# Will this change to a Trainium2 kernel pass its check?

The kernel runs 3 model parts in a row (glmedge, zamba, falcon3) on the 8 cores of one Trainium2 chip. It is written with Tile and Bass and kept as a source tree under src/, which a build step joins into one file. The check builds it, runs it in the instruction-level simulator with the race detector on, and compares the outputs with a reference. The source before the change passes.

## The change

~~~diff
--- a/src/common/vectors.py
+++ b/src/common/vectors.py
@@ -3,29 +3,29 @@
 PLAN = [
     ("rows", "const", 4864, [32, 128], BF16), ("vec", "const", 5120, [128, 32], F32), ("heads", "const", 5248, [128, 3, 8], BF16),
     ("gain", "const", 5312, [128, 16], BF16), ("gainf", "const", 5344, [128, 16], F32), ("wdt", "const", 5408, [128, 16, 8], BF16),
-    ("cosn", "const", 5664, [128, 3, 32], BF16), ("sinn", "const", 5856, [128, 3, 32], BF16), ("xown", "state", 12288, [128, 3, 256], BF16),
+    ("cosn", "const", 5664, [128, 3, 32], BF16), ("sinn", "const", 5856, [128, 3, 32], BF16),
 ]
 GM, ZA, GO, FA, COS, SIN, TAPS = 0, 2, 4, 8, 10, 11, 12
-SMALL = 16 * 12
+SMALL = 16 * 11
 def gain(k):
     k.sp.dma_start(out=k.t.gain[:], in_=k.ins["glmedge_g_a"].rearrange("(p k) -> p k", k=16)).then_inc(k.s.early, 16)
 def angles(k):
     for tile, name in ((k.t.cosn, "cos"), (k.t.sinn, "sin")):
         k.sp.dma_start(out=tile[:], in_=k.ins["glmedge_" + name].rearrange("(p b) i -> p b i", b=3)).then_inc(k.s.angles, 16)
+def taps(k):
+    pid, taps = k.act.partition_id(), k.ins["zamba_taps"]
+    rows = k.t.rows[TAPS:TAPS + 20, :]
+    k.act.dma_start(out=rows[0:16], in_=taps[:, bass.ds(pid * 512, 512)].rearrange("j (b c) -> b j c", b=4)).then_inc(k.s.small, 16)
+    pg = taps[:, 4096:4608].rearrange("j (i c) -> j i c", i=2)[:, :, bass.ds(pid // 2 * 64, 64)]
+    k.act.dma_start(out=rows[16:20].rearrange("j (i c) -> j i c", i=2), in_=pg).then_inc(k.s.small, 16)
 def load(k):
     t, ins = k.t, k.ins
     put = lambda out, source: k.sp.dma_start(out=out, in_=source).then_inc(k.s.small, 16)
-    put(t.xown[:], ins["glmedge_x"].rearrange("(b p) d -> p b d", p=128)[:, :, bass.ds(k.pid * 256, 256)])
     for row, n, name in ((GM, 2, "glmedge_g_m"), (ZA, 2, "zamba_g_a"), (GO, 4, "zamba_g_o"), (FA, 2, "falcon3_g_a")):
         put(t.rows[row:row + n, :], ins[name].rearrange("(m p) -> m p", p=128))
     yield
     put(t.rows[COS:COS + 1, :], ins["falcon3_cos"][:, :])
     put(t.rows[SIN:SIN + 1, :], ins["falcon3_sin"][:, :])
-    taps, pair = ins["zamba_taps"], k.pid // 2
-    put(t.rows[TAPS:TAPS + 16, :], taps[:, bass.ds(k.pid * 512, 512)].rearrange("j (b c) -> b j c", b=4))
-    pg = taps[:, 4096:4608].rearrange("j (i c) -> j i c", i=2)[:, :, bass.ds(pair * 64, 64)]
-    put(t.rows[TAPS + 16:TAPS + 20, :].rearrange("j (i c) -> j i c", i=2), pg)
-    yield
     for i, name in enumerate(("dt_bias", "a_log", "skip")):
         put(t.heads[:, i, :], ins["zamba_" + name][:].unsqueeze(0).to_broadcast([128, 8]))
     yield
--- a/src/glmedge/order.py
+++ b/src/glmedge/order.py
@@ -32,11 +32,13 @@
     qkv.project(k, 2, qkv.Q0)
     attention.mix(k, 0)
     prep.own(k)
-    attend(k, 1)
+    attention.scores(k, 1)
     qkv.project(k, 2, qkv.Q1)
+    attention.exponents(k, 1)
     qkv.values(k, 2)
+    attention.divide(k, 1)
+    qkv.rotate(k, 2)
     attention.transpose(k, 1)
-    qkv.rotate(k, 2)
     attention.mix(k, 1)
     attend(k, 2)
     oproj.project(k, 0)
--- a/src/glmedge/prep.py
+++ b/src/glmedge/prep.py
@@ -1,3 +1,4 @@
+import concourse.bass as bass
 from src.common import consts, norm, vectors
 from src.common.types import AF, BF16, OP
 from src.glmedge import config
@@ -57,7 +58,7 @@
     k.pe.wait_ge(s.small, vectors.SMALL)
     for m in range(2):
         for b in range(3):
-            k.pe.transpose(half[:, m * 384 + b * 128:m * 384 + (b + 1) * 128], t.xown[:, b, m * 128:(m + 1) * 128], t.ident[:])
+            k.pe.transpose(half[:, m * 384 + b * 128:m * 384 + (b + 1) * 128], t.x[:, b, bass.ds(k.own * 256 + m * 128, 128)], t.ident[:])
     vectors.turn(k, half[:, 768:800])
     k.act.wait_ge(s.vec_pe, 1)
     k.act.copy(t.vec[:], half[:, 768:800]).then_inc(s.own_act, 1)
--- a/src/schedule.py
+++ b/src/schedule.py
@@ -19,13 +19,16 @@
     prep.fetch(k, 1)
     stream.emit(k, [kv])
     prep.fetch(k, 2)
-    k.pid = k.sp.partition_id()
     stream.emit(k, [q])
     vectors.angles(k)
     small = vectors.load(k)
-    for load in (o, gate, up):
+    for load in (o, gate):
         stream.emit(k, [load])
         next(small)
+    stream.emit(k, [up])
+    vectors.taps(k)
+    k.own = k.pe.partition_id()
+    k.pid = k.sp.partition_id()
     for layer_loads in (zloads.pair, loads.late, vectors.steps, zloads.early, floads.keys, zloads.last, floads.loads, floads.last):
         stream.emit(k, layer_loads(k))
     k.act.preload_act_table_set(norm.TABLE)
~~~

## Review

The diff reorders the loads in src/schedule.py, moves the tap loads to the act queue and reads k.own on the tensor engine. From the schedule hunk, this look asks what src/schedule.py issues before and after the moved lines.

~~~text
$ cat -n src/schedule.py | sed -n '1,70p'
1	from src.common import consts, exchange, norm, outputs, stream, vectors
2	from src.common.kernel import Kernel
3	from src.glmedge import down, loads, prep
4	from src.glmedge import order as glmedge
5	from src.falcon3 import attend, final, keys, tokens
6	from src.falcon3 import loads as floads
7	from src.falcon3 import oproj as foproj
8	from src.falcon3 import qkv as fqkv
9	from src.zamba import conv, dt, gate, link, project, scan
10	from src.zamba import loads as zloads
11	from src.zamba import oproj as zoproj
12	from src.zamba import prep as zprep
13	FRONT, REAR = (0, 1), (2, 3)
14	def start(k):
15	    kv, q = loads.first(k)
16	    o, gate, up = loads.early(k)
17	    prep.fetch(k, 0)
18	    vectors.gain(k)
19	    prep.fetch(k, 1)
20	    stream.emit(k, [kv])
21	    prep.fetch(k, 2)
22	    k.pid = k.sp.partition_id()
23	    stream.emit(k, [q])
24	    vectors.angles(k)
25	    small = vectors.load(k)
26	    for load in (o, gate, up):
27	        stream.emit(k, [load])
28	        next(small)
29	    for layer_loads in (zloads.pair, loads.late, vectors.steps, zloads.early, floads.keys, zloads.last, floads.loads, floads.last):
30	        stream.emit(k, layer_loads(k))
31	    k.act.preload_act_table_set(norm.TABLE)
32	    exchange.enter(k)
33	    consts.emit(k)
34	    prep.gain(k)
35	def zamba_front(k):
36	    project.statistics(k, 0)
37	    project.project(k, 0, 0)
38	    down.hand_over(k, 1)
39	    project.project(k, 0, 1)
40	    dt.project(k, 0)
41	    project.spread(k, 0)
42	    project.scale(k, 0)
43	    project.gate(k, 0, 0)
44	    down.add(k, 2)
45	    down.tell(k)
46	    project.gate(k, 0, 1)
47	    down.hand_over(k, 2)
48	    for b in range(2):
49	        down.store(k, b)
50	    project.statistics(k, 1)
51	    for part in range(2):
52	        project.project(k, 1, part)
53	    dt.project(k, 1)
54	    project.spread(k, 1)
55	    project.scale(k, 1)
56	    zprep.factors(k)
57	    project.gate_scale(k, 0)
58	    for part in range(2):
59	        project.gate(k, 1, part)
60	    project.statistics(k, 2)
61	    for part in range(2):
62	        project.project(k, 2, part)
63	    dt.project(k, 2)
64	    dt.softplus(k)
65	    project.spread(k, 2)
66	    project.scale(k, 2)
67	    project.gate_scale(k, 1)
68	    down.store(k, 2)
69	    dt.run(k)
70	    for i in range(4):
~~~

Lines 22 to 30 of src/schedule.py show that the old loop called next(small) three times around o, gate and up, and the diff leaves two calls. From the vectors hunk, this look asks how many loads and yields vectors.load holds.

~~~text
$ cat -n src/common/vectors.py | sed -n '1,70p'
1	import concourse.bass as bass
2	from src.common.types import BF16, F32
3	PLAN = [
4	    ("rows", "const", 4864, [32, 128], BF16), ("vec", "const", 5120, [128, 32], F32), ("heads", "const", 5248, [128, 3, 8], BF16),
5	    ("gain", "const", 5312, [128, 16], BF16), ("gainf", "const", 5344, [128, 16], F32), ("wdt", "const", 5408, [128, 16, 8], BF16),
6	    ("cosn", "const", 5664, [128, 3, 32], BF16), ("sinn", "const", 5856, [128, 3, 32], BF16), ("xown", "state", 12288, [128, 3, 256], BF16),
7	]
8	GM, ZA, GO, FA, COS, SIN, TAPS = 0, 2, 4, 8, 10, 11, 12
9	SMALL = 16 * 12
10	def gain(k):
11	    k.sp.dma_start(out=k.t.gain[:], in_=k.ins["glmedge_g_a"].rearrange("(p k) -> p k", k=16)).then_inc(k.s.early, 16)
12	def angles(k):
13	    for tile, name in ((k.t.cosn, "cos"), (k.t.sinn, "sin")):
14	        k.sp.dma_start(out=tile[:], in_=k.ins["glmedge_" + name].rearrange("(p b) i -> p b i", b=3)).then_inc(k.s.angles, 16)
15	def load(k):
16	    t, ins = k.t, k.ins
17	    put = lambda out, source: k.sp.dma_start(out=out, in_=source).then_inc(k.s.small, 16)
18	    put(t.xown[:], ins["glmedge_x"].rearrange("(b p) d -> p b d", p=128)[:, :, bass.ds(k.pid * 256, 256)])
19	    for row, n, name in ((GM, 2, "glmedge_g_m"), (ZA, 2, "zamba_g_a"), (GO, 4, "zamba_g_o"), (FA, 2, "falcon3_g_a")):
20	        put(t.rows[row:row + n, :], ins[name].rearrange("(m p) -> m p", p=128))
21	    yield
22	    put(t.rows[COS:COS + 1, :], ins["falcon3_cos"][:, :])
23	    put(t.rows[SIN:SIN + 1, :], ins["falcon3_sin"][:, :])
24	    taps, pair = ins["zamba_taps"], k.pid // 2
25	    put(t.rows[TAPS:TAPS + 16, :], taps[:, bass.ds(k.pid * 512, 512)].rearrange("j (b c) -> b j c", b=4))
26	    pg = taps[:, 4096:4608].rearrange("j (i c) -> j i c", i=2)[:, :, bass.ds(pair * 64, 64)]
27	    put(t.rows[TAPS + 16:TAPS + 20, :].rearrange("j (i c) -> j i c", i=2), pg)
28	    yield
29	    for i, name in enumerate(("dt_bias", "a_log", "skip")):
30	        put(t.heads[:, i, :], ins["zamba_" + name][:].unsqueeze(0).to_broadcast([128, 8]))
31	    yield
32	def steps(k):
33	    k.sp.dma_start(out=k.t.wdt[:], in_=k.ins["zamba_w_dt"].rearrange("(k p) c -> p k c", p=128)).then_inc(k.s.steps, 16)
34	    return []
35	def turn(k, half):
36	    k.pe.wait_ge(k.s.small, SMALL)
37	    k.pe.transpose(half, k.t.rows[:], k.t.ident[0:32, 0:32]).then_inc(k.s.vec_pe, 1)
~~~

The diff removes xown, moves SMALL from 16 times 12 to 16 times 11 and introduces k.own. This look asks for every use over src of xown, of the small semaphore and SMALL, of k.pid and k.own, and of partition_id.

~~~text
$ grep -rnE 'xown|\.small|SMALL|k\.pid|k\.own|partition_id|"x"|t\.x\b|"own|taps' src
src/schedule.py:22:    k.pid = k.sp.partition_id()
src/common/vectors.py:6:    ("cosn", "const", 5664, [128, 3, 32], BF16), ("sinn", "const", 5856, [128, 3, 32], BF16), ("xown", "state", 12288, [128, 3, 256], BF16),
src/common/vectors.py:9:SMALL = 16 * 12
src/common/vectors.py:17:    put = lambda out, source: k.sp.dma_start(out=out, in_=source).then_inc(k.s.small, 16)
src/common/vectors.py:18:    put(t.xown[:], ins["glmedge_x"].rearrange("(b p) d -> p b d", p=128)[:, :, bass.ds(k.pid * 256, 256)])
src/common/vectors.py:24:    taps, pair = ins["zamba_taps"], k.pid // 2
src/common/vectors.py:25:    put(t.rows[TAPS:TAPS + 16, :], taps[:, bass.ds(k.pid * 512, 512)].rearrange("j (b c) -> b j c", b=4))
src/common/vectors.py:26:    pg = taps[:, 4096:4608].rearrange("j (i c) -> j i c", i=2)[:, :, bass.ds(pair * 64, 64)]
src/common/vectors.py:36:    k.pe.wait_ge(k.s.small, SMALL)
src/zamba/loads.py:11:    u, group = k.ins["zamba_w_u"].rearrange("(k p) c -> p k c", p=128), k.pid // 2
src/zamba/loads.py:17:    return _halves(k, plan.V, u[:, :, bass.ds(k.pid * 512, 512)], ((s.qkv_pe, 3), (s.ffn_pe, 6))) + _halves(k, plan.Z, z, (None, None))
src/glmedge/plan.py:3:    ("x", "gather", 12384, [128, 3, 2048], BF16), ("xg", "gather", 24768, [128, 16, 384], BF16),
src/glmedge/prep.py:7:    k.sp.dma_start(out=k.t.x[:, b, :], in_=k.ins["glmedge_x"][b * 128:(b + 1) * 128, :]).then_inc(sem, 16)
src/glmedge/prep.py:19:    chunks = t.x[:, b, :].rearrange("p (q k) -> p q k", k=16)
src/glmedge/prep.py:37:    k.act.activation(k.t.junk[:], k.t.x[:, b, :], AF.Square, accum_out=k.t.ss[:, b:b + 1]).then_inc(k.s.stat_act, 1)
src/glmedge/prep.py:57:    k.pe.wait_ge(s.small, vectors.SMALL)
src/glmedge/prep.py:60:            k.pe.transpose(half[:, m * 384 + b * 128:m * 384 + (b + 1) * 128], t.xown[:, b, m * 128:(m + 1) * 128], t.ident[:])
~~~

The counts close: four puts, then cos, sin and three heads make nine, plus two taps make the eleven that SMALL now names, and two yields meet two next calls. No xown use remains after the diff, which also replaces the one on prep.py line 60. This look asks what orders the x loads of prep.py line 7 before the tensor engine transposes.

~~~text
$ cat -n src/glmedge/prep.py | sed -n '1,80p'
1	from src.common import consts, norm, vectors
2	from src.common.types import AF, BF16, OP
3	from src.glmedge import config
4	BANKS = (0, 1, 6, 7)
5	def fetch(k, b):
6	    sem = (k.s.x0, k.s.x1, k.s.x2)[b]
7	    k.sp.dma_start(out=k.t.x[:, b, :], in_=k.ins["glmedge_x"][b * 128:(b + 1) * 128, :]).then_inc(sem, 16)
8	def gain(k):
9	    t, s = k.t, k.s
10	    k.dve.wait_ge(s.early, 16)
11	    k.dve.tensor_copy(t.gainf[:], t.gain[:]).then_inc(s.tab_dve, 1)
12	def double(k):
13	    t, s = k.t, k.s
14	    k.dve.wait_ge(s.angles, 32)
15	    for to, of in ((t.cosd, t.cosn), (t.sind, t.sinn)):
16	        k.dve.tensor_copy(to[:, :, 0:64].rearrange("p b (i two) -> p b i two", two=2), of[:].unsqueeze(3).to_broadcast([128, 3, 32, 2])).then_inc(s.tab_dve, 1)
17	def transpose(k, b):
18	    t, s = k.t, k.s
19	    chunks = t.x[:, b, :].rearrange("p (q k) -> p q k", k=16)
20	    if b == 0:
21	        k.pe.wait_ge(s.const_dve, consts.IDENT)
22	        k.dve.wait_ge(s.tab_dve, 1)
23	    k.pe.wait_ge((s.x0, s.x1, s.x2)[b], 16)
24	    for g in range(4):
25	        n, half = 4 * b + g, k.bank[BANKS[g]][:].bitcast(BF16)
26	        if n >= 4:
27	            k.pe.wait_ge(s.prep_dve, n - 3)
28	        for i in range(4):
29	            last = k.pe.transpose(half[:, i * 128:(i + 1) * 128], chunks[:, :, 4 * g + i], t.ident[:])
30	        last.then_inc(s.prep_pe, 1)
31	        k.dve.wait_ge(s.prep_pe, n + 1)
32	        k.dve.tensor_tensor(out=t.xg[:, 4 * g:4 * g + 4, b * 128:(b + 1) * 128], in0=half[:, 0:512].rearrange("p (i t) -> p i t", i=4),
33	                            in1=t.gainf[:, 4 * g:4 * g + 4].unsqueeze(2).to_broadcast([128, 4, 128]), op=OP.mult).then_inc(s.prep_dve, 1)
34	def statistics(k, b):
35	    k.act.wait_ge((k.s.x0, k.s.x1, k.s.x2)[b], 16)
36	    k.act.wait_ge(k.s.stat_act, b)
37	    k.act.activation(k.t.junk[:], k.t.x[:, b, :], AF.Square, accum_out=k.t.ss[:, b:b + 1]).then_inc(k.s.stat_act, 1)
38	    k.act.wait_ge(k.s.stat_act, b + 1)
39	    k.act.wait_ge(k.s.const_dve, consts.IDENT)
40	    norm.root(k, slice(b, b + 1), config.FEATURES, config.EPS, 2 * b)
41	def scale_tables(k):
42	    k.dve.wait_ge(k.s.tab_act, 1)
43	    k.dve.wait_ge(k.s.bc_act, 3)
44	    rows = k.t.bc[:, 0:3, :].rearrange("p b t -> p (b t)").unsqueeze(1).to_broadcast([128, 2, 384])
45	    k.dve.tensor_tensor(out=k.t.tables[:], in0=k.t.tables[:], in1=rows, op=OP.mult).then_inc(k.s.tab_dve, 1)
46	def turn_tables(k):
47	    t, s, half = k.t, k.s, k.bank[4][:].bitcast(BF16)
48	    k.pe.wait_ge(s.tab_dve, 3)
49	    for i, of in enumerate((t.cosd, t.sind)):
50	        for b in range(3):
51	            last = k.pe.transpose(half[:, (3 * i + b) * 128:(3 * i + b + 1) * 128], of[:, b, :], t.ident[:])
52	    last.then_inc(s.tab_pe, 1)
53	    k.act.wait_ge(s.tab_pe, 1)
54	    k.act.copy(t.tables[:].rearrange("p i (q b) -> p i b q", b=3), half[:, 0:768].rearrange("p (i b q) -> p i b q", i=2, b=3)).then_inc(s.tab_act, 1)
55	def own(k):
56	    t, s, half = k.t, k.s, k.bank[5][:].bitcast(BF16)
57	    k.pe.wait_ge(s.small, vectors.SMALL)
58	    for m in range(2):
59	        for b in range(3):
60	            k.pe.transpose(half[:, m * 384 + b * 128:m * 384 + (b + 1) * 128], t.xown[:, b, m * 128:(m + 1) * 128], t.ident[:])
61	    vectors.turn(k, half[:, 768:800])
62	    k.act.wait_ge(s.vec_pe, 1)
63	    k.act.copy(t.vec[:], half[:, 768:800]).then_inc(s.own_act, 1)
64	    k.act.copy(t.xT[:], half[:, 0:768].rearrange("p (m t) -> p m t", m=2)).then_inc(s.own_act, 1)
65	    k.pool.wait_ge(s.own_act, 2)
66	    for m in range(2):
67	        k.pool.tensor_scalar(out=t.xTg[:, m, :], in0=t.xT[:, m, :], scalar1=t.vec[:, vectors.GM + m:vectors.GM + m + 1], scalar2=None, op0=OP.mult).then_inc(s.own_pool, 1)
~~~

The grep showed t.x declared on line 3 of src/glmedge/plan.py in the gather pool at 12384, next to xg, and prep.own now reads x late. This look asks which other tiles of that plan claim the bytes of x, which start at 12384.

~~~text
$ cat -n src/glmedge/plan.py | sed -n '1,50p'
1	from src.common.types import BF16, F32
2	PLAN = [
3	    ("x", "gather", 12384, [128, 3, 2048], BF16), ("xg", "gather", 24768, [128, 16, 384], BF16),
4	    ("xT", "state", 0, [128, 2, 384], BF16), ("xTg", "state", 1536, [128, 2, 384], F32), ("x1", "state", 4608, [128, 2, 384], F32),
5	    ("x2", "state", 7680, [128, 2, 384], BF16), ("hid", "message", 12928, [128, 6, 384], BF16),
6	    ("p", "keys", 0, [128, 6, 384], BF16), ("pT", "keys", 4608, [128, 2, 3, 384], BF16), ("junk", "keys", 9216, [128, 2048], BF16),
7	    ("cosd", "keys", 13312, [128, 3, 128], BF16), ("sind", "keys", 14080, [128, 3, 128], BF16), ("stat", "keys", 14848, [128, 4, 6], F32),
8	    ("tables", "scratch", 0, [128, 2, 384], F32), ("raw", "scratch", 3072, [128, 2, 3, 128], BF16),
9	    ("ra", "scratch", 5632, [128, 3, 128], F32), ("rb", "scratch", 7168, [128, 3, 128], F32), ("rot", "scratch", 8704, [128, 3, 384], BF16),
10	    ("v", "scratch", 11008, [128, 3, 128], BF16),
11	    ("gs", "scratch", 0, [128, 2, 384], F32), ("us", "scratch", 3072, [128, 2, 384], F32), ("silu", "scratch", 6144, [128, 2, 384], F32),
12	    ("sq", "scratch", 11776, [128, 2, 2, 128], BF16),
13	]
14	WKV, WQ, WO, WGU, WD = 0, 1, 2, (3, 6), (9, 10, 0)
15	FULL_WD = (32, 32, 64)
~~~

The order hunk splits attend(k, 1) into scores, exponents and divide and moves qkv.rotate before attention.transpose. This look asks for the full order in src/glmedge/order.py, above all what runs between the x readers and prep.own.

~~~text
$ cat -n src/glmedge/order.py | sed -n '1,70p'
1	from src.common import clock, norm
2	from src.glmedge import attention, down, ffn, oproj, prep, qkv
3	from src.zamba import prep as zprep
4	FRONT, REAR = (0, 1), (2, 3)
5	def emit(k):
6	    clock.keep(k, 24, 7)
7	    for b in range(2):
8	        prep.transpose(k, b)
9	        prep.statistics(k, b)
10	    qkv.project(k, 0, qkv.K)
11	    qkv.project(k, 0, qkv.V)
12	    prep.transpose(k, 2)
13	    prep.statistics(k, 2)
14	    qkv.project(k, 1, qkv.K)
15	    qkv.project(k, 1, qkv.V)
16	    qkv.project(k, 0, qkv.Q0)
17	    qkv.project(k, 0, qkv.Q1)
18	    prep.double(k)
19	    prep.turn_tables(k)
20	    norm.spread(k, 0, 5, 6, 3)
21	    prep.scale_tables(k)
22	    qkv.values(k, 0)
23	    qkv.project(k, 1, qkv.Q0)
24	    qkv.rotate(k, 0)
25	    qkv.project(k, 1, qkv.Q1)
26	    qkv.values(k, 1)
27	    qkv.project(k, 2, qkv.K)
28	    attend(k, 0)
29	    qkv.project(k, 2, qkv.V)
30	    qkv.rotate(k, 1)
31	    attention.transpose(k, 0)
32	    qkv.project(k, 2, qkv.Q0)
33	    attention.mix(k, 0)
34	    prep.own(k)
35	    attend(k, 1)
36	    qkv.project(k, 2, qkv.Q1)
37	    qkv.values(k, 2)
38	    attention.transpose(k, 1)
39	    qkv.rotate(k, 2)
40	    attention.mix(k, 1)
41	    attend(k, 2)
42	    oproj.project(k, 0)
43	    oproj.residual(k, 0)
44	    attention.transpose(k, 2)
45	    oproj.hand_over(k, 0)
46	    attention.mix(k, 2)
47	    for b in (1, 2):
48	        oproj.project(k, b)
49	        oproj.residual(k, b)
50	        oproj.hand_over(k, b)
51	    oproj.tell(k)
52	    feed(k, 0)
53	    feed(k, 1)
54	    feed(k, 2)
55	    feed(k, 3)
56	    feed(k, 4)
57	    down.project(k, 0, FRONT + REAR)
58	    feed(k, 5)
59	    zprep.emit(k)
60	    down.project(k, 1, FRONT + REAR)
61	    down.add(k, 0)
62	    down.project(k, 2, (0,))
63	    down.hand_over(k, 0)
64	    down.project(k, 2, (1, 2, 3))
65	    down.add(k, 1)
66	def attend(k, b):
67	    attention.scores(k, b)
68	    attention.exponents(k, b)
69	    attention.divide(k, b)
70	def feed(k, f):
~~~

The order hunk keeps attention.scores, exponents, divide, transpose and mix in their order for block 1 but places the qkv calls differently among them. This look asks for the tiles, waits and increments inside each of these functions of src/glmedge/attention.py.

~~~text
$ cat -n src/glmedge/attention.py | sed -n '1,80p'
1	from src.common import consts, exchange, softmax
2	from src.common.types import BF16
3	from src.glmedge import config
4	def scores(k, b):
5	    t, s, n = k.t, k.s, (b + 1) * 128
6	    if b == 0:
7	        k.pe.wait_ge(s.const_pool, consts.MASKS)
8	        k.pe.wait_ge(s.prep_dve, 12)
9	    k.pe.wait_ge(s.qkv_dve, 3 * b + 3)
10	    for h in range(2):
11	        ps, u = k.bank[6 + h], 2 * b + h
12	        if b > 0:
13	            k.pe.wait_ge(s.att_act, u - 1)
14	        k.pe.matmul(ps[:, :n], t.rot[:, 1 + h, b * 128:(b + 1) * 128], t.rot[:, 0, :n], start=True, stop=False)
15	        k.pe.matmul(ps[:, n - 128:n], t.ident[:], t.mask[:], start=False, stop=True).then_inc(s.att_pe, 1)
16	def exponents(k, b):
17	    t, s, n, two = k.t, k.s, (b + 1) * 128, slice(2 * b, 2 * b + 2)
18	    k.dve.wait_ge(s.att_pe, 2 * b + 2)
19	    softmax.shift(k, k.psum[:, 6:8, 0:n], [t.stat[:, i, two] for i in range(4)], config.SCALE, s.att_max, 2 * b)
20	    k.act.wait_ge(s.att_max, 2 * b + 2)
21	    for u in (2 * b, 2 * b + 1):
22	        softmax.exponent(k, t.p[:, u, :n], k.bank[6 + u % 2][:, :n], t.stat[:, 1, u:u + 1], t.stat[:, 2, u:u + 1], config.SCALE).then_inc(s.att_act, 1)
23	def divide(k, b):
24	    t, s, n, two = k.t, k.s, (b + 1) * 128, slice(2 * b, 2 * b + 2)
25	    k.dve.wait_ge(s.att_act, 2 * b + 2)
26	    rows = [(t.p[:, u, :n], t.stat[:, 3, u:u + 1]) for u in (2 * b, 2 * b + 1)]
27	    softmax.divide(k, rows, [t.stat[:, i, two] for i in range(4)], s.att_dve, 3 * b)
28	def transpose(k, b):
29	    t, s, half = k.t, k.s, k.bank[0][:].bitcast(BF16)
30	    k.pe.wait_ge(s.prep_dve, 12)
31	    k.pe.wait_ge(s.att_pt, b)
32	    for h in range(2):
33	        k.pe.wait_ge(s.att_dve, 3 * b + h + 2)
34	        for r in range(b + 1):
35	            last = k.pe.transpose(half[:, h * 384 + r * 128:h * 384 + (r + 1) * 128], t.p[:, 2 * b + h, r * 128:(r + 1) * 128], t.ident[:])
36	    last.then_inc(s.att_tp, 1)
37	    k.act.wait_ge(s.att_tp, b + 1)
38	    k.act.copy(t.pT[:, :, 0:b + 1, b * 128:(b + 1) * 128], half[:, 0:768].rearrange("p (h r t) -> p h r t", h=2, r=3)[:, :, 0:b + 1, :]).then_inc(s.att_pt, 1)
39	def mix(k, b):
40	    t, s, ps = k.t, k.s, k.bank[1]
41	    k.pe.wait_ge(s.v_act, b + 1)
42	    k.pe.wait_ge(s.att_mix, b)
43	    k.pe.wait_ge(s.att_pt, b + 1)
44	    for h in range(2):
45	        for r in range(b + 1):
46	            last = k.pe.matmul(ps[:, h * 128:(h + 1) * 128], t.v[:, r, :], t.pT[:, h, r, b * 128:(b + 1) * 128], start=r == 0, stop=r == b)
47	    last.then_inc(s.att_pv, 1)
48	    k.act.wait_ge(s.att_pv, b + 1)
49	    k.act.copy(t.m_mix[:, b, :], ps[:, 0:256]).then_inc(s.att_mix, 1)
50	    k.pool.wait_ge(s.att_mix, b + 1)
51	    if b == 0:
52	        k.pool.wait_ge(s.entered, 16)
53	    exchange.send(k, exchange.MIX, b, t.m_mix[:, b, :], s.sent)
~~~

The x semaphores close the load side: lines 23 to 29 of prep.py wait for each x block on the tensor engine before line 60. What remains is the end of x: attention.mix(k, 0) stands before prep.own and sends through exchange.send at line 53 of attention.py. This look asks where sent blocks land, by offset and pool, and when a peer may send.

~~~text
$ cat -n src/common/exchange.py | sed -n '1,60p'
1	from src.common.types import BF16, F32, GROUPS, I32
2	MIX, X1, PART, X2, ZPART = range(5)
3	KIND = ("mix", "x1", "part", "x2", "zpart")
4	TO_EACH = (False, False, True, False, True)
5	WIDTH = (256, 258, 258, 258, 258)
6	BYTES = 3 * 3 * 8 * 258 * 2
7	SPARE = 12384
8	CREDITS = 2
9	PLAN = [
10	    ("g_mix", "gather", 0, [128, 3, 8, 256], BF16), ("g_x2", "gather", 0, [128, 3, 8, 258], BF16),
11	    ("g_x1", "gather", 12384, [128, 3, 8, 258], BF16), ("g_part", "gather", 24768, [128, 3, 8, 258], BF16),
12	    ("m_mix", "message", 0, [128, 3, 256], BF16), ("m_x1", "message", 1536, [128, 3, 258], BF16),
13	    ("m_x2", "message", 3104, [128, 3, 258], BF16), ("m_part", "message", 4672, [128, 2, 8, 258], BF16),
14	]
15	def place(k, kind, b):
16	    return (k.t.g_mix, k.t.g_x1, k.t.g_part, k.t.g_x2, k.t.g_part)[kind][:, b]
17	def sums(k, kind, b):
18	    return place(k, kind, b)[:, :, 256:258].bitcast(F32).rearrange("p r o -> p (r o)")
19	def enter(k):
20	    k.pool.remote_sem_update_broadcast(k.s.entered, k.s.told, bir_kernel_barrier=GROUPS)
21	def to_all(k, out, message, here, sent):
22	    k.pool.remote_dma_broadcast_einops(out.bitcast(I32), message.bitcast(I32), remote_sem=here, local_sem=sent, repeat="R p c -> S p R c")
23	def to_columns(k, out, message, here, sent):
24	    k.pool.remote_dma_broadcast_einops(out.bitcast(I32), message.bitcast(I32), remote_sem=here, local_sem=sent, repeat="R p c -> S p (R c)")
25	def to_each(k, out, message, here, sent):
26	    k.pool.remote_dma_broadcast_einops(out.bitcast(I32), message.bitcast(I32), remote_sem=here, local_sem=sent, rearrange="R p S c -> S p R c")
27	def send(k, kind, b, message, sent):
28	    out, here = place(k, kind, b)[:, :, 0:message.shape[-1]], k.s.recv[kind][b]
29	    if TO_EACH[kind]:
30	        to_each(k, out, message, here, sent)
31	    else:
32	        to_all(k, out, message, here, sent)
33	def tell(k, c, kind):
34	    k.pool.remote_sem_update_broadcast(k.s.credit[c], k.s.told, release=[place(k, kind, b) for b in range(3)])
~~~

The lines of src/glmedge/plan.py put x in gather from 12384, but pools are named and have bases not shown yet. This look asks which tiles of all plans lie in the gather pool, where m_mix lies, and where the pool bases are set.

~~~text
$ grep -rnE '"gather"|"state"|m_mix|g_mix|entered' src
src/common/norm.py:4:    ("ss", "state", 13824, [128, 12], F32), ("rs", "state", 13888, [128, 12], F32), ("eight", "state", 13952, [128, 8], F32),
src/common/norm.py:5:    ("bc", "state", 9216, [128, 6, 128], F32),
src/common/outputs.py:3:PLAN = [("nat", "state", 12288, [128, 3, 256], BF16)]
src/common/arena.py:16:    "const": (CONST, STATE), "state": (STATE, MESSAGE), "message": (MESSAGE, GATHER), "gather": (GATHER, WEIGHTS),
src/common/stream.py:6:    ("late", "gather", exchange.SPARE, [128, SLOT_BYTES // 2], BF16),
src/common/vectors.py:6:    ("cosn", "const", 5664, [128, 3, 32], BF16), ("sinn", "const", 5856, [128, 3, 32], BF16), ("xown", "state", 12288, [128, 3, 256], BF16),
src/common/exchange.py:10:    ("g_mix", "gather", 0, [128, 3, 8, 256], BF16), ("g_x2", "gather", 0, [128, 3, 8, 258], BF16),
src/common/exchange.py:11:    ("g_x1", "gather", 12384, [128, 3, 8, 258], BF16), ("g_part", "gather", 24768, [128, 3, 8, 258], BF16),
src/common/exchange.py:12:    ("m_mix", "message", 0, [128, 3, 256], BF16), ("m_x1", "message", 1536, [128, 3, 258], BF16),
src/common/exchange.py:16:    return (k.t.g_mix, k.t.g_x1, k.t.g_part, k.t.g_x2, k.t.g_part)[kind][:, b]
src/common/exchange.py:20:    k.pool.remote_sem_update_broadcast(k.s.entered, k.s.told, bir_kernel_barrier=GROUPS)
src/common/sems.py:14:    out_pe out_act y_sent yo_done sent told entered
src/zamba/plan.py:4:    ("zs", "gather", 20576, [128, 2, 512], BF16),
src/zamba/plan.py:9:    ("ga", "state", 0, [128, 512], BF16), ("gg", "state", 1024, [128, 512], BF16), ("gq", "state", 2048, [128, 4, 128], BF16),
src/zamba/plan.py:10:    ("zy", "state", 3072, [128, 2, 128], F32), ("nrun", "state", 4096, [128, 384], BF16), ("th", "state", 4864, [128, 512], BF16),
src/zamba/plan.py:11:    ("dx", "state", 5888, [128, 3, 8], F32), ("dl", "state", 5984, [128, 3, 8], F32), ("dt", "state", 6080, [128, 3, 8], F32),
src/zamba/plan.py:12:    ("dh", "state", 6176, [128, 3, 8], F32), ("da", "state", 6272, [128, 3, 8], F32), ("dr", "state", 6368, [128, 3, 8], F32),
src/zamba/plan.py:13:    ("split", "state", 6464, [128, 2, 3, 24], BF16), ("ea", "state", 6752, [128, 8], F32), ("skip", "state", 6784, [128, 4], BF16),
src/zamba/plan.py:14:    ("go", "state", 6816, [128, 4], BF16), ("run", "state", 6848, [128, 384], BF16),
src/glmedge/plan.py:3:    ("x", "gather", 12384, [128, 3, 2048], BF16), ("xg", "gather", 24768, [128, 16, 384], BF16),
src/glmedge/plan.py:4:    ("xT", "state", 0, [128, 2, 384], BF16), ("xTg", "state", 1536, [128, 2, 384], F32), ("x1", "state", 4608, [128, 2, 384], F32),
src/glmedge/plan.py:5:    ("x2", "state", 7680, [128, 2, 384], BF16), ("hid", "message", 12928, [128, 6, 384], BF16),
src/glmedge/attention.py:49:    k.act.copy(t.m_mix[:, b, :], ps[:, 0:256]).then_inc(s.att_mix, 1)
src/glmedge/attention.py:52:        k.pool.wait_ge(s.entered, 16)
src/glmedge/attention.py:53:    exchange.send(k, exchange.MIX, b, t.m_mix[:, b, :], s.sent)
~~~

The landing places are shown: g_mix spans 0 to 12288 in gather and misses x, but g_x1 starts at 12384, exactly on x. Hazard one is a peer's X1 arriving before prep.own reads x; line 6 of src/common/stream.py adds hazard two, late at SPARE 12384. This look follows oproj.hand_over from src/glmedge/order.py: what must a peer await before sending X1?

~~~text
$ cat -n src/glmedge/oproj.py | sed -n '1,60p'
1	from src.common import exchange, matmul, norm, stream, vectors
2	from src.common.types import AF, OP
3	from src.glmedge import plan
4	def bank(k, b):
5	    return k.bank[3 - b % 2]
6	def _squares(k, b):
7	    return k.t.sq[:, b % 2]
8	def project(k, b):
9	    s, w = k.s, stream.view(k, plan.WO, 16, 256)
10	    if b == 0:
11	        k.pe.wait_ge(s.full[plan.WO], 32)
12	    k.pe.wait_ge(s.v_act, (2, 3, 3)[b])
13	    if b == 2:
14	        k.pe.wait_ge(s.oproj_dve, 3)
15	    k.pe.wait_ge(s.recv[exchange.MIX][b], 16)
16	    heads = exchange.place(k, exchange.MIX, b)
17	    for m in range(2):
18	        pairs = [(w[:, c, m * 128:(m + 1) * 128], heads[:, c // 2, c % 2 * 128:c % 2 * 128 + 128]) for c in range(16)]
19	        last = matmul.run(k, bank(k, b)[:, m * 128:(m + 1) * 128], pairs)
20	    last.then_inc(s.oproj_pe, 1)
21	def residual(k, b):
22	    t, s, cols, ps = k.t, k.s, slice(b * 128, (b + 1) * 128), bank(k, b)
23	    k.dve.wait_ge(s.own_pool, 2)
24	    k.dve.wait_ge(s.oproj_pe, b + 1)
25	    k.dve.tensor_tensor(out=t.x1[:, :, cols], in0=ps[:, 0:256].rearrange("p (m t) -> p m t", m=2), in1=t.xT[:, :, cols], op=OP.add).then_inc(s.oproj_dve, 1)
26	    for m in range(2):
27	        k.dve.scalar_tensor_tensor(out=t.m_x1[:, b, m * 128:(m + 1) * 128], in0=ps[:, m * 128:(m + 1) * 128], scalar=t.vec[:, vectors.GM + m:vectors.GM + m + 1],
28	                                   in1=t.xTg[:, m, cols], op0=OP.mult, op1=OP.add).then_inc(s.oproj_dve, 1)
29	    k.act.wait_ge(s.oproj_dve, 3 * b + 1)
30	    if b == 2:
31	        k.act.wait_ge(s.ss_pe, 1)
32	    k.act.activation(_squares(k, b), t.x1[:, :, cols], AF.Square).then_inc(s.oproj_act, 1)
33	def hand_over(k, b):
34	    s, ps = k.s, k.bank[5][:, 448 + b:449 + b]
35	    if b == 0:
36	        k.pe.wait_ge(s.own_act, 2)
37	    k.pe.wait_ge(s.oproj_act, b + 1)
38	    norm.partial(k, _squares(k, b), ps)
39	    norm.attach(k, b + 1, ps, k.t.m_x1[:, b, 256:])
40	    k.pool.wait_ge(s.ss_dve, b + 1)
41	    exchange.send(k, exchange.X1, b, k.t.m_x1[:, b, :], s.sent)
42	def tell(k):
43	    k.pool.wait_ge(k.s.oproj_pe, 3)
44	    exchange.tell(k, 0, exchange.MIX)
~~~

Line 15 of oproj.py makes project(k, 0) await MIX block 0 from the peers; lines 23, 36, 37 and 40 use local counts, and send adds no credit wait, so nothing shown makes a peer await prep.own. Next, from the order hunk: which waits, engines and banks in src/glmedge/qkv.py bear on moving rotate(k, 2) ahead of transpose(k, 1), and could they block?

~~~text
$ cat -n src/glmedge/qkv.py | sed -n '1,80p'
1	from src.common import consts, matmul, stream
2	from src.common.types import AF, OP
3	from src.glmedge import plan
4	K, Q0, Q1, V = range(4)
5	def project(k, b, i):
6	    t, s, ps = k.t, k.s, k.bank[2 + b % 2]
7	    kv, q = stream.view(k, plan.WKV, 2, 16, 128), stream.view(k, plan.WQ, 16, 256)
8	    x, out = t.xg[:, :, b * 128:(b + 1) * 128], ps[:, i * 128:(i + 1) * 128]
9	    if i == K:
10	        if b == 0:
11	            k.pe.wait_ge(s.full[plan.WKV], 32)
12	        elif b == 2:
13	            k.pe.wait_ge(s.v_act, 1)
14	        k.pe.wait_ge(s.prep_dve, 4 * b + 4)
15	    elif (i, b) == (Q0, 0):
16	        k.pe.wait_ge(s.full[plan.WQ], 32)
17	    if i == V:
18	        matmul.run(k, out, [(x[:, c, :], kv[:, 1, c, :]) for c in range(16)])
19	        return
20	    w = kv[:, 0] if i == K else q[:, :, i * 128 - 128:i * 128]
21	    last = matmul.run(k, out, [(w[:, c, :], x[:, c, :]) for c in range(16)])
22	    if i < Q1:
23	        return
24	    last.then_inc(s.qkv_pe, 1)
25	    k.act.wait_ge(s.qkv_pe, b + 1)
26	    if b == 2:
27	        k.act.wait_ge(s.qkv_dve, 3)
28	    k.act.copy(t.raw[:, b % 2], ps[:, 0:384].rearrange("p (i t) -> p i t", i=3)).then_inc(s.qkv_act, 1)
29	def rotate(k, b):
30	    t, s, ps = k.t, k.s, k.bank[4]
31	    three, cols = [128, 3, 128], slice(b * 128, (b + 1) * 128)
32	    table = lambda i: t.tables[:, i, cols].unsqueeze(1).to_broadcast(three)
33	    k.pe.wait_ge(s.const_dve, consts.PERM)
34	    k.pe.wait_ge(s.tab_act, 1)
35	    k.pe.wait_ge(s.qkv_act, b + 1)
36	    k.pe.wait_ge(s.qkv_dve, 3 * b)
37	    k.pe.matmul(ps[:, 0:384], t.perm[:], t.raw[:, b % 2].rearrange("p i t -> p (i t)"), start=True, stop=True).then_inc(s.perm_pe, 1)
38	    k.dve.wait_ge(s.qkv_act, b + 1)
39	    k.dve.wait_ge(s.tab_dve, 4)
40	    k.dve.wait_ge(s.qkv_dve, 3 * b)
41	    k.dve.tensor_tensor(out=t.ra[:], in0=t.raw[:, b % 2], in1=table(0), op=OP.mult).then_inc(s.qkv_dve, 1)
42	    k.dve.wait_ge(s.perm_pe, b + 1)
43	    k.dve.tensor_tensor(out=t.rb[:], in0=ps[:, 0:384].rearrange("p (i t) -> p i t", i=3), in1=table(1), op=OP.mult).then_inc(s.qkv_dve, 1)
44	    k.dve.wait_ge(s.qkv_dve, 3 * b + 2)
45	    k.dve.tensor_tensor(out=t.rot[:, :, cols], in0=t.ra[:], in1=t.rb[:], op=OP.add).then_inc(s.qkv_dve, 1)
46	def values(k, b):
47	    k.act.wait_ge(k.s.norm_act, 2 * b + 2)
48	    k.act.activation(k.t.v[:, b, :], k.bank[2 + b % 2][:, 384:512], AF.Copy, scale=k.t.rs[:, b:b + 1]).then_inc(k.s.v_act, 1)
~~~

The qkv lines show no block: rotate(k, 2) waits at lines 35 and 36 on counts from project(k, 2, Q1) and rotate(k, 1), both earlier, and uses bank 4. Hazard two, late at SPARE on x, is open. Which events guard late and the end of x, and does any release or lifetime code name x?

~~~text
$ grep -rnE '\blate\b|LATE|SPARE|release|prep_dve|stat_act|def (open|close|free|emit|place|tiles?)\(|overlap|lifetime|credit' src
src/schedule.py:29:    for layer_loads in (zloads.pair, loads.late, vectors.steps, zloads.early, floads.keys, zloads.last, floads.loads, floads.last):
src/common/arena.py:13:KEYS = WEIGHTS + stream.LATE * stream.SLOT_BYTES
src/common/arena.py:19:def place(nc):
src/common/stream.py:3:SLOTS, SLOT_BYTES, LATE = 12, 8192, 11
src/common/stream.py:5:    ("weights", "weights", 0, [128, LATE, SLOT_BYTES // 2], BF16),
src/common/stream.py:6:    ("late", "gather", exchange.SPARE, [128, SLOT_BYTES // 2], BF16),
src/common/stream.py:9:    flat = k.t.weights[:, slot, :] if slot < LATE else k.t.late[:]
src/common/stream.py:19:def emit(k, loads):
src/common/consts.py:9:def emit(k):
src/common/exchange.py:7:SPARE = 12384
src/common/exchange.py:15:def place(k, kind, b):
src/common/exchange.py:34:    k.pool.remote_sem_update_broadcast(k.s.credit[c], k.s.told, release=[place(k, kind, b) for b in range(3)])
src/common/sems.py:5:    prep_pe prep_dve tab_dve tab_pe tab_act own_act own_pool stat_act norm_act norm_pe bc_act
src/common/sems.py:26:    s.credit = ring("credit", exchange.CREDITS)
src/build.py:181:    def place(name):
src/zamba/gate.py:4:def emit(k, b):
src/zamba/scan.py:3:def tile(b, g, r):
src/zamba/prep.py:4:def emit(k):
src/zamba/oproj.py:17:        k.pool.wait_ge(s.credit[1], 16)
src/glmedge/down.py:42:        k.pool.wait_ge(s.credit[0], 16)
src/glmedge/order.py:5:def emit(k):
src/glmedge/attention.py:8:        k.pe.wait_ge(s.prep_dve, 12)
src/glmedge/attention.py:30:    k.pe.wait_ge(s.prep_dve, 12)
src/glmedge/loads.py:19:def late(k):
src/glmedge/qkv.py:14:        k.pe.wait_ge(s.prep_dve, 4 * b + 4)
src/glmedge/prep.py:27:            k.pe.wait_ge(s.prep_dve, n - 3)
src/glmedge/prep.py:33:                            in1=t.gainf[:, 4 * g:4 * g + 4].unsqueeze(2).to_broadcast([128, 4, 128]), op=OP.mult).then_inc(s.prep_dve, 1)
src/glmedge/prep.py:36:    k.act.wait_ge(k.s.stat_act, b)
src/glmedge/prep.py:37:    k.act.activation(k.t.junk[:], k.t.x[:, b, :], AF.Square, accum_out=k.t.ss[:, b:b + 1]).then_inc(k.s.stat_act, 1)
src/glmedge/prep.py:38:    k.act.wait_ge(k.s.stat_act, b + 1)
src/falcon3/tokens.py:3:def emit(k):
src/falcon3/final.py:3:def emit(k):
~~~

For late, the grep shows stream.py line 9 choosing k.t.late for slot 11, but not its gate, so that hazard stays open. For x, it lists credit waits at down.py line 42 and zamba/oproj.py line 17, neither on the X1 path, and no release naming x. The question left for the check: does the detector report X1 against the late read of x?

## Verdict

1. The change drops xown; prep.own transposes t.x on the tensor engine, after attention.mix(k, 0). Taps move to the act queue; the steps of block 1 attention keep their order, with the qkv calls placed differently among them.
2. Counts close: 4 + 2 + 3 + 2 = 11 small loads match SMALL; two yields match two next calls. Loading of x is covered by prep.py line 23.
3. Order closes on the lines read: rotate(k, 2) waits on qkv_act 3 and qkv_dve 6 (qkv.py 35, 36), both produced earlier, and its bank 4 is not transpose's bank 0.
4. Memory: x is at gather 12384 (glmedge/plan.py 3), as is g_x1 (exchange.py 11). g_mix takes 3*8*256*2 = 12288 bytes from 0 and misses x.
5. Before, the x reads in prep.transpose and statistics preceded mix(k, 0) on pe and act. A core's MIX block 0 therefore told peers that x was finished, and oproj.py line 15 makes a peer await it before X1 block 0.
6. Now own reads all three x blocks after that MIX message. The peer's path to X1 block 0 (oproj.py 15, 23 to 41) awaits nothing later from this core, and send takes no credit. The write to g_x1 block 0 and the read of x block 0 are unordered, even if timing likely keeps the values right.
7. Open: late also starts at SPARE 12384; its gate was not read. It could add a second race. The weightiest risk, step 6, likely fires.

Forecast: data race.

## The check

~~~text
tile_stack_glmedge_zamba_falcon3.py: 46 modules, 1614 lines
E   concourse.bass_interp.WorkerRaceCondition: Worker process crashed during simulation: 1 (exit code 1), 2 (exit code 1), 4 (exit code 1), 5 (exit code 1), 6 (exit code 1), 7 (exit code 1), 8 (exit code 1)
E   Worker 1 raised bass_rust.RaceCondition: Multi-core race on timed_kernel/g_x1_119: prior op issued by core 0, current op issued by core 7 (detected on core 0)
E   WRITE(timed_kernel/g_x1_119) without proper synchronization with prior op READ(timed_kernel/x_128) which is core 0 PE instruction #269, but this WRITE is only synchronized with core 0 PE instructions through #267.
E   Prior Instruction I-754 :  PE Matmult out=[dt.bfloat16@psum_set+5248:[[8192, 128], [1, 128]]] in=[dt.bfloat16@timed_kernel/ident_94_set:[[128, 128], [1, 128]], dt.bfloat16@timed_kernel/x_128_set:R[PE_tmp_4461][[6144, 128], [1, 128]]] start_tensor_calc=True stop_tensor_calc=True is_transpose=True tile_size=(128, 128) tile_position=(0, 0)  layer=timed_kernel
E   Current Instruction I-921 :  PL RemoteDMABroadcastHostgenTriggerAnt wait:S[ss_dve]>=1 out=[dt.int32@timed_kernel/g_x1_119_set:[[3096, 128], [1, 1032]]] in=[dt.int32@timed_kernel/m_x1_122_set:[[387, 128], [1, 129]]] contiguous_bytes=516 remote_sem=216 remote_sem_name=recv_x10 local_sem_update=SyncUpdate(sync_type='semaphore', id=194, ant_name='sent', update_mode='sem-add-imm', update_value=16, update_reg=None) src_stride_d=0 src_stride_i=262144 src_stride_j=0 dst_stride_s=516 dst_stride_i=262144 dst_stride_j=0 dim_i=128 dim_j=1 dst_shared=False cce=0 cce_dtype=0 replica_group_size=8 port_peer_only=False  layer=timed_kernel
E   Prior READ AP: PhysicalAccessPattern(ap=[[6144, 128], [1, 128]], offset=2048, dtype=dt.bfloat16, dynamic_ap_info=None, memref='timed_kernel/x_128', memsetref='timed_kernel/x_128_set', shape_register=None, bass_ap=None)
E   Current WRITE AP: PhysicalAccessPattern(ap=[[3096, 128], [1, 129]], offset=903, dtype=dt.int32, dynamic_ap_info=None, memref='timed_kernel/g_x1_119', memsetref='timed_kernel/g_x1_119_set', shape_register=None, bass_ap=None)
E   Shadow view of prior READ:334
E   Shadow view of current WRITE:543
E   Prior Instruction Traceback:
E     File "test_sim_stack_glmedge_zamba_falcon3.py", line 1161, in test_tile_stack_glmedge_zamba_falcon3
E       _rtest()
E     File "test_sim_stack_glmedge_zamba_falcon3.py", line 867, in test_tile_stack_glmedge_zamba_falcon3
E       _ret = tile_stack_glmedge_zamba_falcon3_kernel(tc, ins, outs)
E     File "src/main.py:16, in tile_stack_glmedge_zamba_falcon3_kernel
E       schedule__run(tc, ins, outs)
E     File "src/schedule.py:150, in schedule__run
E       glmedge_order__emit(k)
E     File "src/glmedge/order.py:34, in glmedge_order__emit
E       glmedge_prep__own(k)
E     File "src/glmedge/prep.py:61, in glmedge_prep__own
E       k.pe.transpose(half[:, m * 384 + b * 128:m * 384 + (b + 1) * 128], t.x[:, b, glmedge_prep__bass.ds(k.own * 256 + m * 128, 128)], t.ident[:])
E   Current Instruction Traceback:
E     File "test_sim_stack_glmedge_zamba_falcon3.py", line 1161, in test_tile_stack_glmedge_zamba_falcon3
E       _rtest()
E     File "test_sim_stack_glmedge_zamba_falcon3.py", line 867, in test_tile_stack_glmedge_zamba_falcon3
E       _ret = tile_stack_glmedge_zamba_falcon3_kernel(tc, ins, outs)
E     File "src/main.py:16, in tile_stack_glmedge_zamba_falcon3_kernel
E       schedule__run(tc, ins, outs)
E     File "src/schedule.py:150, in schedule__run
E       glmedge_order__emit(k)
E     File "src/glmedge/order.py:47, in glmedge_order__emit
E       glmedge_oproj__hand_over(k, 0)
E     File "src/glmedge/oproj.py:41, in glmedge_oproj__hand_over
E       common_exchange__send(k, common_exchange__X1, b, k.t.m_x1[:, b, :], s.sent)
E     File "src/common/exchange.py:32, in common_exchange__send
E       common_exchange__to_all(k, out, message, here, sent)
E     File "src/common/exchange.py:22, in common_exchange__to_all
E       k.pool.remote_dma_broadcast_einops(out.bitcast(common_types__I32), message.bitcast(common_types__I32), remote_sem=here, local_sem=sent, repeat="R p c -> S p R c")
E     File "concourse/bass.py", line 830, in remote_dma_broadcast_einops
E   (The other workers' errors are in this exception's `raised`, and on stderr.)
1 failed
~~~

## Finding the cause

The check answered: X1 block 0 from core 7 raced with the x read of prep.own on core 0, as feared. Whether late, placed at SPARE on the same bytes by src/common/stream.py lines 6 and 9, is gated after that x read was left open. This look asks which waits emit puts before a load into a slot.

~~~text
$ cat -n src/common/stream.py | sed -n '1,50p'
1	from src.common import exchange
2	from src.common.types import BF16
3	SLOTS, SLOT_BYTES, LATE = 12, 8192, 11
4	PLAN = [
5	    ("weights", "weights", 0, [128, LATE, SLOT_BYTES // 2], BF16),
6	    ("late", "gather", exchange.SPARE, [128, SLOT_BYTES // 2], BF16),
7	]
8	def view(k, slot, *dims):
9	    flat = k.t.weights[:, slot, :] if slot < LATE else k.t.late[:]
10	    n = 1
11	    for d in dims:
12	        n *= d
13	    names = " ".join(f"d{j}" for j in range(len(dims)))
14	    return flat[:, 0:n].rearrange(f"p ({names}) -> p {names}", **{f"d{j}": d for j, d in enumerate(dims)})
15	def area(k, slot, count, *dims):
16	    flat = k.t.weights[:, slot:slot + count, :].rearrange("p s c -> p (s c)")
17	    names = " ".join(f"d{j}" for j in range(len(dims)))
18	    return flat.rearrange(f"p ({names}) -> p {names}", **{f"d{j}": d for j, d in enumerate(dims)})
19	def emit(k, loads):
20	    for slot, free, parts in loads:
21	        if free is not None:
22	            k.sp.wait_ge(*free)
23	        assert len(parts) == 2
24	        for out, source in parts:
25	            k.sp.dma_start(out=out, in_=source).then_inc(k.s.full[slot], 16)
~~~

Line 19 of src/glmedge/loads.py defines late, which src/schedule.py emits after the change's taps and pid lines. This look asks which slots and guard semaphores the glmedge loads name, so that the slot 11 write into x can be set against prep.own.

~~~text
$ cat -n src/glmedge/loads.py | sed -n '1,50p'
1	from src.common import exchange, stream
2	from src.glmedge import plan
3	def _w(k, name):
4	    return k.ins["glmedge_" + name]
5	def first(k):
6	    to = stream.view(k, plan.WKV, 2, 16, 128)
7	    kv = (plan.WKV, None, [(to[:, i], _w(k, n).rearrange("(p k) c -> p k c", k=16)) for i, n in enumerate(("w_k", "w_v"))])
8	    to, of = stream.view(k, plan.WQ, 16, 256), _w(k, "w_q").rearrange("(p k) c -> p k c", k=16)
9	    return [kv, (plan.WQ, None, [(to[:, a:a + 8, :], of[:, a:a + 8, :]) for a in (0, 8)])]
10	def _columns(k, first, half):
11	    to, out = stream.area(k, first, 3, 2, 16, 384), []
12	    for i, name in enumerate(("w_gate", "w_up")):
13	        of = _w(k, name).rearrange("(k p) c -> p k c", p=128)[:, :, 384 * half:384 * half + 384]
14	        out.append((first + i, None, [(to[:, i, a:a + 8, :], of[:, a:a + 8, :]) for a in (0, 8)]))
15	    return out
16	def early(k):
17	    to, of = stream.view(k, plan.WO, 16, 256), _w(k, "w_o").rearrange("(k p) c -> p k c", p=128)
18	    return [(plan.WO, None, [(to[:, a:a + 8, :], of[:, a:a + 8, :]) for a in (0, 8)])] + _columns(k, plan.WGU[0], 0)
19	def late(k):
20	    k.sp.wait_ge(k.s.recv[exchange.X1][2], 16)
21	    out, of = _columns(k, plan.WGU[1], 1), _w(k, "w_down").rearrange("(j p) c -> p j c", p=128)
22	    for i, free in enumerate((None, None, (k.s.qkv_pe, 3))):
23	        to = stream.view(k, plan.WD[i], 2, 2048)
24	        out.append((plan.WD[i], free, [(to[:, j], of[:, 2 * i + j]) for j in range(2)]))
25	    return out
~~~

prep.own writes bank 5, and order.py line 20 passes 5 to norm.spread; placing own earlier shortens the distance to that spread. This look asks over src for every use of bank 5 and of the semaphores own_act, own_pool and vec_pe.

~~~text
$ grep -rnE 'bank\[5\]|own_act|own_pool|vec_pe|norm\.spread|bc_act' src
src/common/norm.py:22:    k.pe.wait_ge(s.bc_act, n)
src/common/norm.py:27:    k.act.copy(t.bc[:, n % 6:n % 6 + count, :], ps.rearrange("p (i t) -> p i t", i=count)).then_inc(s.bc_act, count)
src/common/vectors.py:37:    k.pe.transpose(half, k.t.rows[:], k.t.ident[0:32, 0:32]).then_inc(k.s.vec_pe, 1)
src/common/sems.py:4:    const_dve const_pool early angles small steps vec_pe x0 x1 x2
src/common/sems.py:5:    prep_pe prep_dve tab_dve tab_pe tab_act own_act own_pool stat_act norm_act norm_pe bc_act
src/common/sems.py:9:    ffn_pe ffn_dve ffn_act down_pe down_dve down_act add_pe x2_dve x2_act
src/zamba/project.py:15:            k.pe.wait_ge(s.down_act, 6)
src/zamba/project.py:33:    norm.spread(k, 6 + b, 5, 18 + 3 * b)
src/zamba/project.py:37:    k.dve.wait_ge(s.bc_act, 7 + b)
src/zamba/gate.py:29:    s, ps = k.s, k.bank[5][:, 384 + b:385 + b]
src/zamba/gate.py:32:        k.pe.wait_ge(s.bc_act, 9)
src/zamba/gate.py:35:        k.pe.wait_ge(s.bc_act, 10)
src/zamba/prep.py:8:    k.dve.wait_ge(s.own_act, 2)
src/zamba/oproj.py:23:    t, s, cols, ps = k.t, k.s, slice(b * 128, (b + 1) * 128), k.bank[5]
src/zamba/oproj.py:30:    norm.spread(k, 9 + b, 5, 27 + 3 * b, first=256)
src/zamba/oproj.py:31:    k.dve.wait_ge(s.bc_act, 10 + b)
src/zamba/oproj.py:39:    outputs.turn(k, 1, b, k.t.x3, k.bank[5][:])
src/glmedge/down.py:16:    partial.groups(k, b, b, span, (0, 1, 2), weights, features, (s.down_pe, s.down_act, s.down_dve))
src/glmedge/down.py:18:        k.pool.wait_ge(s.down_act, 2 * b + 2)
src/glmedge/down.py:47:    k.pe.wait_ge(k.s.bc_act, (7, 7, 9)[b])
src/glmedge/down.py:50:    outputs.turn(k, 0, b, k.t.x2, k.bank[5][:])
src/glmedge/order.py:20:    norm.spread(k, 0, 5, 6, 3)
src/glmedge/ffn.py:13:    norm.spread(k, 3 + b, 5, 3 * b + 9)
src/glmedge/ffn.py:34:    k.dve.wait_ge(s.bc_act, 4 + b)
src/glmedge/prep.py:44:    k.dve.wait_ge(k.s.bc_act, 3)
src/glmedge/prep.py:57:    t, s, half = k.t, k.s, k.bank[5][:].bitcast(BF16)
src/glmedge/prep.py:63:    k.act.wait_ge(s.vec_pe, 1)
src/glmedge/prep.py:64:    k.act.copy(t.vec[:], half[:, 768:800]).then_inc(s.own_act, 1)
src/glmedge/prep.py:65:    k.act.copy(t.xT[:], half[:, 0:768].rearrange("p (m t) -> p m t", m=2)).then_inc(s.own_act, 1)
src/glmedge/prep.py:66:    k.pool.wait_ge(s.own_act, 2)
src/glmedge/prep.py:68:        k.pool.tensor_scalar(out=t.xTg[:, m, :], in0=t.xT[:, m, :], scalar1=t.vec[:, vectors.GM + m:vectors.GM + m + 1], scalar2=None, op0=OP.mult).then_inc(s.own_pool, 1)
src/glmedge/oproj.py:23:    k.dve.wait_ge(s.own_pool, 2)
src/glmedge/oproj.py:34:    s, ps = k.s, k.bank[5][:, 448 + b:449 + b]
src/glmedge/oproj.py:36:        k.pe.wait_ge(s.own_act, 2)
src/falcon3/tokens.py:4:    t, s, ps = k.t, k.s, k.bank[5][:, 448:480]
~~~

loads.late waits at line 20 of src/glmedge/loads.py for X1 block 2, and its slots come from plan.WGU and WD (9, 10, 0), so no slot 11 load shows there. src/schedule.py line 29 emitted zloads.pair ahead of it. Does zloads.pair load without such a wait?

~~~text
$ cat -n src/zamba/loads.py | sed -n '1,50p'
1	import concourse.bass as bass
2	from src.common import stream
3	from src.zamba import plan
4	def _halves(k, slots, of, free):
5	    out = []
6	    for i, slot in enumerate(slots):
7	        to = stream.view(k, slot, 8, 512)
8	        out.append((slot, free[i], [(to[:, a:a + 4, :], of[:, 8 * i + a:8 * i + a + 4, :]) for a in (0, 4)]))
9	    return out
10	def pair(k):
11	    u, group = k.ins["zamba_w_u"].rearrange("(k p) c -> p k c", p=128), k.pid // 2
12	    to = stream.view(k, plan.PG, 16, 128)
13	    return [(plan.PG, (k.s.oproj_pe, 3), [(to[:, :, 64 * i:64 * i + 64], u[:, :, bass.ds(group * 64 + c, 64)]) for i, c in enumerate((4096, 4352))])]
14	def early(k):
15	    s = k.s
16	    u, z = (k.ins["zamba_" + name].rearrange("(k p) c -> p k c", p=128) for name in ("w_u", "w_z"))
17	    return _halves(k, plan.V, u[:, :, bass.ds(k.pid * 512, 512)], ((s.qkv_pe, 3), (s.ffn_pe, 6))) + _halves(k, plan.Z, z, (None, None))
18	def last(k):
19	    of, out = k.ins["zamba_w_o"].rearrange("(j p) c -> p j c", p=128), []
20	    for i, slot in enumerate(plan.O):
21	        to = stream.view(k, slot, 2, 2048)
22	        out.append((slot, (k.s.ffn_pe, 12), [(to[:, j], of[:, 2 * i + j]) for j in range(2)]))
23	    return out
~~~

The bank 5 grep leads to norm.spread, with bc_act set at line 27 of src/common/norm.py and awaited by the vector engine at prep.py line 44. This look asks which engines write and read bank 5 in the spread of order.py line 20, for an own placed before mix(k, 0).

~~~text
$ cat -n src/common/norm.py | sed -n '1,50p'
1	from src.common.types import AF, F32
2	TABLE = "natural_log_exp_and_others"
3	PLAN = [
4	    ("ss", "state", 13824, [128, 12], F32), ("rs", "state", 13888, [128, 12], F32), ("eight", "state", 13952, [128, 8], F32),
5	    ("bc", "state", 9216, [128, 6, 128], F32),
6	]
7	def eps_tile(k, eps):
8	    return {1e-6: k.t.eps6, 1e-5: k.t.eps5}[eps]
9	def gathered(k, n, parts, width, eps):
10	    k.act.wait_ge(k.s.norm_act, 3 * n - 3)
11	    k.act.activation(k.t.eight[:], parts, AF.Copy, accum_out=k.t.ss[:, n:n + 1]).then_inc(k.s.norm_act, 1)
12	    root(k, slice(n, n + 1), width, eps, 3 * n - 2)
13	def root(k, cols, width, eps, before):
14	    t, s = k.t, k.s
15	    k.act.wait_ge(s.norm_act, before)
16	    k.act.activation(t.rs[:, cols], t.ss[:, cols], AF.Ln, bias=eps_tile(k, eps)[:], scale=1.0 / width).then_inc(s.norm_act, 1)
17	    k.act.wait_ge(s.norm_act, before + 1)
18	    k.act.activation(t.rs[:, cols], t.rs[:, cols], AF.Exp, scale=-0.5).then_inc(s.norm_act, 1)
19	def spread(k, n, bank, ready, count=1, first=0):
20	    t, s, ps = k.t, k.s, k.bank[bank][:, first:first + 128 * count]
21	    k.pe.wait_ge(s.norm_act, ready)
22	    k.pe.wait_ge(s.bc_act, n)
23	    for i in range(count):
24	        last = k.pe.matmul(ps[:, i * 128:(i + 1) * 128], t.rs[:, n + i:n + i + 1].to_broadcast([128, 128]), t.identf[:], start=True, stop=True)
25	    last.then_inc(s.norm_pe, count)
26	    k.act.wait_ge(s.norm_pe, n + count)
27	    k.act.copy(t.bc[:, n % 6:n % 6 + count, :], ps.rearrange("p (i t) -> p i t", i=count)).then_inc(s.bc_act, count)
28	def partial(k, squares, out, last=True):
29	    blocks = squares.shape[1]
30	    for m in range(blocks):
31	        ins = k.pe.matmul(out, squares[:, m, :], k.t.ones[:, 0:1], start=m == 0, stop=m == blocks - 1)
32	    if last:
33	        ins.then_inc(k.s.ss_pe, 1)
34	def attach(k, count, ps, message):
35	    k.dve.wait_ge(k.s.ss_pe, count)
36	    k.dve.tensor_copy(message.bitcast(F32), ps).then_inc(k.s.ss_dve, 1)
~~~

Line 13 of src/zamba/loads.py gates pair on oproj_pe 3, which the tensor engine raises after prep.own. Lines 24 to 27 of norm.py fill bank 5 on pe and drain it on act before bc_act, and prep.py line 44 has dve await bc_act 3. Does placing own ahead of mix(k, 0) cure the race?

The message names core 7's X1 block 0 send writing g_x1 on core 0 while it is ordered only after tensor-engine instruction 267 of core 0; instruction 269, a transpose in prep.own, reads x block 1. Both tiles start at gather 12384. The slice of core 7 starts at 903 * 4 = 3612 bytes and spans 129 * 4 = 516, so it ends at 4128, past the start of x block 1 at 2048 * 2 = 4096. On its way to that send a peer awaits MIX block 0 (oproj.py line 15), sent by attention.mix(k, 0), which order.py issues before prep.own. The change to prep.py that reads t.x instead of xown set it off.

~~~diff
--- a/src/glmedge/order.py
+++ b/src/glmedge/order.py
@@ -30,8 +30,8 @@
     qkv.rotate(k, 1)
     attention.transpose(k, 0)
     qkv.project(k, 2, qkv.Q0)
+    prep.own(k)
     attention.mix(k, 0)
-    prep.own(k)
     attention.scores(k, 1)
     qkv.project(k, 2, qkv.Q1)
     attention.exponents(k, 1)
~~~

The six x transposes now precede the block 0 mix matmuls on the tensor engine, so att_pv, att_mix and the MIX message follow them, and each X1 write follows that message. The race should be gone and the check likely passes; bank 5 is free by bc_act 3 through tab_dve and qkv_dve.

~~~text
tile_stack_glmedge_zamba_falcon3.py: 46 modules, 1614 lines
Relative error of output 0 in the simulator: 4.443e-03
Relative error of output 1 in the simulator: 6.790e-03
Relative error of output 2 in the simulator: 7.849e-03
1 passed
~~~

The fix was run again with one part left out at a time (lines of the changed kernel):
- src/glmedge/order.py:33: needed; without it: E   concourse.bass_interp.DeadlockException: Deadlock detected!
- src/glmedge/order.py:34: needed; without it: E   concourse.bass_interp.WorkerRaceCondition: Worker process crashed during simulation: 1 (exit code 1), 2 (exit code 1), 3 (exit code 1), 4 (exit code 1), 5 (exit code 1), 6 (exit code 1), 7 (exit c

## Why

In src/glmedge/prep.py the change makes own transpose t.x instead of xown. The tile x begins at gather offset 12384 (src/glmedge/plan.py line 3), as does g_x1 (src/common/exchange.py line 11). In src/glmedge/order.py own followed attention.mix(k, 0), which sends MIX block 0; a peer's oproj.project(k, 0) awaits that block before its X1 send. The failing run reports RaceCondition: core 7's write to g_x1 is synchronized with core 0's PE instructions only through #267, while #269 reads x. Moving own ahead of mix(k, 0), with the rest of the change kept, made the check pass, which bears this out.

In these runs, reading x on PE after the MIX block 0 matmuls raced with a peer's X1 write, while placing the PE reads of x before them held.

Read before the verdict: src/schedule.py:1-70, src/common/vectors.py:1-70, src/glmedge/prep.py:1-80, src/glmedge/plan.py:1-50, src/glmedge/order.py:1-70, src/glmedge/attention.py:1-80, src/common/exchange.py:1-60, src/glmedge/oproj.py:1-60, src/glmedge/qkv.py:1-80.
